# Will this change to a Trainium2 kernel pass its check?

The kernel runs 3 model parts in a row (f5, fnetb, gmlpl) on the 8 cores of one Trainium2 chip. It is written with Tile and Bass and kept as a source tree under src/, which a build step joins into one file. The check builds it, runs it in the instruction-level simulator with the race detector on, and compares the outputs with a reference. The source before the change passes.

## The change

~~~diff
--- a/src/common/consts.py
+++ b/src/common/consts.py
@@ -3,7 +3,7 @@
 from src.common.stream import BIAS_BYTES
 PLAN = [
     ("twice_f", 1024, "start", "end"), ("ident", 256, "start", "end"), ("ones", 1024, "start", "end"),
-    ("ones_f", 512, "start", "end"), ("minus_half", 32, "start", "end"), ("fold_f", 256, "start", "end"),
+    ("ones_f", 512, "start", "end"), ("zeros", 1024, "start", "end"), ("minus_half", 32, "start", "end"), ("fold_f", 256, "start", "end"),
     ("fold", 128, "start", "end"), ("bias_rows", BIAS_BYTES, "start", "end"),
 ]
 class Consts:
@@ -18,6 +18,8 @@
         nc.vector.tensor_copy(self.ident[:], self.twice_f[:, 0:128])
         self.ones = env.sb("ones", [128, 512])
         nc.vector.memset(self.ones[:], 1.0)
+        self.zeros = env.sb("zeros", [128, 512])
+        nc.gpsimd.memset(self.zeros[:], 0.0)
         self.ones_f = env.sb("ones_f", [128, 128], F32)
         nc.vector.memset(self.ones_f[:], 1.0)
         self.minus_half = env.sb("minus_half", [128, 8], F32)
--- a/src/common/norms.py
+++ b/src/common/norms.py
@@ -1,11 +1,14 @@
 from src.common.env import ALU, F32
-def stats(env, src, groups, tag, ps_bank):
+from src.common.warm import warm
+def stats(env, src, groups, tag, ps_bank, keep_warm=0, warm_bank=7):
     nc, n = env.nc, 128 // groups
     every = env.sb(f"{tag}_ev", [128, 6 * groups], F32)
     nc.vector.bn_stats(every[:, 0:6], src)
     ps = env.ps(f"{tag}_ps", ps_bank, (128, 6 * (groups - 1)))
     for s in range(1, groups):
         nc.tensor.matmul(ps[:, 6 * s - 6:6 * s], env.consts.twice_f[:, s * n:s * n + 128], every[:, 0:6], start=True, stop=True)
+    if keep_warm:
+        warm(env, keep_warm, warm_bank)
     nc.vector.tensor_copy(every[:, 6:], ps[:])
     mv = env.sb(f"{tag}_mv", [128, 2], F32)
     nc.vector.bn_aggr(mv[:], every[:])
--- a/src/common/warm.py
+++ b/src/common/warm.py
@@ -1,5 +1,5 @@
 def warm(env, n, bank, size=512):
-    ps = env.ps("warm", bank)
+    ps, zeros = env.ps("warm", bank), env.consts.zeros
     for _ in range(n):
-        env.nc.tensor.matmul(ps[:, 0:size], env.consts.ident[:], env.consts.ones[:, 0:size], start=True, stop=True)
+        env.nc.tensor.matmul(ps[:, 0:size], zeros[:, 0:128], zeros[:, 0:size], start=True, stop=True)
 
--- a/src/f5/attention.py
+++ b/src/f5/attention.py
@@ -1,59 +1,62 @@
 from concourse import mybir
 from src.common.env import ACT, ALU, F32
 from src.f5 import config as C
-TILES = [(g, q) for g in range(3) for q in range(2)]
-def cols(tile):
-    g, q = tile
+UNITS = [(h, g) for g in (1, 2, 0) for h in range(2)]
+def cols(g, q):
     return slice(256 * g + q, 256 * g + 256, 2)
-def maximum(env, q, k, h, j, neg):
+def maxima(env, unit, q_a, k_a, neg):
+    nc, (h, g) = env.nc, UNITS[unit]
+    for q in range(2):
+        ps = env.ps("s_ps", 2 * q, (128, 2, 512))
+        for u in range(2):
+            nc.tensor.matmul(ps[:, u, 0:384], q_a[h][:, cols(g, q)], k_a[h][:, 384 * u:384 * u + 384], start=True, stop=True)
+        nc.vector.tensor_reduce(neg[:, 2 * unit + q:2 * unit + q + 1], ps[:, :, 0:384], mybir.AxisListType.XY, ALU.max, negate=True)
+def append(env, unit, neg, q_a):
+    nc, (h, g) = env.nc, UNITS[unit]
+    ps = env.ps("m_ps", 6, (1, 2, 128))
+    for q in range(2):
+        nc.tensor.matmul(ps[:, q, :], neg[:, 2 * unit + q:2 * unit + q + 1], env.consts.ident[:], start=True, stop=True)
+    nc.scalar.copy(q_a[h][64:65, 256 * g:256 * g + 256].rearrange("a (p q) -> a q p", q=2), ps[:])
+def weights(env, unit, q_a, k_a, p):
+    nc, (h, g) = env.nc, UNITS[unit]
+    for i in range(0, 6, 2):
+        ps = env.ps("e_ps", 4 + (3 * unit + i // 2) % 2, (128, 2, 256))
+        for j in range(2):
+            nc.tensor.matmul(ps[:, j, :], k_a[h][:, 128 * (i + j):128 * (i + j) + 128], q_a[h][:, 256 * g:256 * g + 256], start=True, stop=True)
+        nc.scalar.activation(p[h][:, i:i + 2, 256 * g:256 * g + 256], ps[:], ACT.Exp, scale=0.125)
+def product(env, unit, ps, p, v):
+    h, g = UNITS[unit]
+    for q in range(2):
+        for i in range(6):
+            env.nc.tensor.matmul(ps[:, q, h, :], p[h][:, i, cols(g, q)], v[:, i, h, :], start=i == 0, stop=i == 5)
+def finish(env, ps, out):
     nc = env.nc
-    ps = env.ps("s_ps", 2 * (j % 2), (128, 2, 512))
-    for u in range(2):
-        nc.tensor.matmul(ps[:, u, 0:384], q[h][:, cols(TILES[j])], k[h][:, 384 * u:384 * u + 384], start=True, stop=True)
-    nc.vector.tensor_reduce(neg[:, 6 * h + j:6 * h + j + 1], ps[:, :, 0:384], mybir.AxisListType.XY, ALU.max, negate=True)
-def append_maxima(env, neg, h, q_a):
-    nc = env.nc
-    ps = env.ps("m_ps", 4 + 2 * h, (128, 2, 512))
-    for j in range(6):
-        nc.tensor.matmul(ps[0:1, j // 4, 128 * (j % 4):128 * (j % 4) + 128], neg[:, 6 * h + j:6 * h + j + 1], env.consts.ident[:], start=True, stop=True)
-    row = q_a[64:65, :].rearrange("a (g p q) -> a g q p", g=3, q=2)
-    nc.vector.tensor_copy(row[:, 0:2], ps[0:1, 0, :].rearrange("a (g q p) -> a g q p", g=2, q=2))
-    nc.scalar.copy(row[:, 2], ps[0:1, 1, 0:256].rearrange("a (q p) -> a q p", q=2))
-def weights(env, q_a, k_a, h, i, p):
-    nc = env.nc
-    ps = env.ps("e_ps", 4 + 2 * ((i + h) % 2), (128, 2, 512))
-    for u in range(2):
-        nc.tensor.matmul(ps[:, u, 0:384], k_a[:, 128 * i:128 * i + 128], q_a[:, 384 * u:384 * u + 384], start=True, stop=True)
-    nc.scalar.activation(p[:, i, :].rearrange("p (u t) -> p u t", u=2), ps[:, :, 0:384], ACT.Exp, scale=0.125)
-def product(env, ps, p, v, h, j):
-    for i in range(6):
-        env.nc.tensor.matmul(ps[:, j % 2, h, :], p[:, i, cols(TILES[j])], v[:, i, h, :], start=i == 0, stop=i == 5)
-def finish(env, ps, c_v, out, j):
-    nc = env.nc
-    rec = env.sb("rec", [128, 2], F32)
-    nc.vector.reciprocal(rec[:], ps[:, j % 2, :, 64])
-    for h in range(2):
-        nc.vector.scalar_tensor_tensor(out[:, 64 * h:64 * h + 64], ps[:, j % 2, h, 0:64], rec[:, h:h + 1], c_v[:, 64 * h:64 * h + 64], ALU.mult, ALU.add)
-def run(env, q, k, v, c_v):
+    rec = env.sb("rec", [128, 2, 2, 1], F32)
+    nc.vector.reciprocal(rec[:], ps[:, :, :, 64:65])
+    nc.vector.tensor_tensor(out.rearrange("p q (h e) -> p q h e", h=2), ps[:, :, :, 0:64], rec[:].to_broadcast([128, 2, 2, 64]), ALU.mult)
+def run(env, q_a, k_a, v, value_steps):
     neg = env.sb("neg_m", [128, 12])
     p = [env.sb(f"p{h}", [128, 6, C.T]) for h in range(2)]
-    for j in range(6):
-        maximum(env, q, k, 0, j, neg)
-    append_maxima(env, neg, 0, q[0])
-    for i in range(6):
-        weights(env, q[0], k[0], 0, i, p[0])
-        maximum(env, q, k, 1, i, neg)
-    append_maxima(env, neg, 1, q[1])
-    ps = {a: env.ps(f"mix_ps{a}", a, (128, 2, 2, 65)) for a in range(3)}
-    for i, j in enumerate((2, 3, 4, 5, 0, 1)):
-        weights(env, q[1], k[1], 1, i, p[1])
-        product(env, ps[j // 2], p[0], v, 0, j)
     out = {g.name: env.sb(f"mix_{g.name}", [128, g.slots, 128]) for g in (C.LATE, C.EARLY)}
-    for a in (1, 2, 0):
-        for j in (2 * a, 2 * a + 1):
-            product(env, ps[a], p[1], v, 1, j)
-        for j in (2 * a, 2 * a + 1):
-            finish(env, ps[a], c_v, out["late"][:, j - 2, :] if a else out["early"][:, j, :], j)
-        if a != 1:
-            yield out["late" if a else "early"]
+    slots = {1: out["late"][:, 0:2], 2: out["late"][:, 2:4], 0: out["early"][:, 0:2]}
+    maxima(env, 0, q_a, k_a, neg)
+    ps = None
+    for unit in range(7):
+        for step in value_steps[2 * unit:2 * unit + 2]:
+            step()
+        if unit < 6:
+            append(env, unit, neg, q_a)
+        if unit < 5:
+            maxima(env, unit + 1, q_a, k_a, neg)
+        if unit < 6:
+            weights(env, unit, q_a, k_a, p)
+        if unit >= 1:
+            h, g = UNITS[unit - 1]
+            if h == 0:
+                ps = env.ps("mix_ps", 7, (128, 2, 2, 65))
+            product(env, unit - 1, ps, p, v)
+            if h == 1:
+                finish(env, ps, slots[g])
+                if g != 1:
+                    yield out["late" if g else "early"]
 
--- a/src/f5/block.py
+++ b/src/f5/block.py
@@ -44,7 +44,7 @@
     tmp, x1 = env.fp(f"tmp_{name}", [128, W]), env.fp(f"x1_{name}", [128, W])
     nc.vector.tensor_tensor(tmp[:], ps[:, 0:W], gate_a[:], ALU.mult)
     nc.vector.tensor_tensor(x1[:], tmp[:], xb[:], ALU.add)
-    mv = norms.stats(env, x1[:], group.G, f"ln_{name}", banks[0])
+    mv = norms.stats(env, x1[:], group.G, f"ln_{name}", banks[0], 5 if group is C.LATE else 0)
     norms.rstd(env, mv[:, 1:2], mv[:, 1:2], C.EPS)
     h = env.sb(f"h_{name}", [128, W])
     nc.vector.tensor_scalar(h[:], x1[:], mv[:, 0:1], mv[:, 1:2], ALU.subtract, ALU.mult)
--- a/src/f5/config.py
+++ b/src/f5/config.py
@@ -34,17 +34,17 @@
     ("mod1", 32, "f5_qkv", "f5_qkv"), ("mod0", 32, "f5_qkv", "f5_qkv"),
     ("xhat0", 2048, "f5_mod", "f5_qkv"), ("xhat1", 2048, "f5_mod", "f5_qkv"), ("x_st0", 64, "f5_mod", "f5_qkv"),
     ("x_st1", 64, "f5_mod", "f5_qkv"), ("x_mv0", 32, "f5_mod", "f5_qkv"), ("x_mv1", 32, "f5_mod", "f5_qkv"),
-    ("xT", 12288, "f5_mod", "f5_qkv"),
-    ("wqkv", 6144, "start", "f5_qkv"), ("wqkv_m", 6144, "f5_front", "f5_qkv"), ("bqkv", 768, "start", "f5_qkv"),
-    ("c_row", 1536, "f5_qkv", "f5_qkv"), ("c_col", 32, "f5_qkv", "f5_qkv"), ("c_v", 512, "f5_qkv", "f5_att"),
+    ("xT", 12288, "f5_mod", "f5_att"),
+    ("wqkv", 6144, "start", "f5_qkv"), ("wqkv_m", 6144, "f5_front", "f5_att"), ("bqkv", 768, "start", "f5_qkv"),
+    ("c_row", 1024, "f5_qkv", "f5_qkv"), ("c_col", 32, "f5_qkv", "f5_qkv"), ("c_v", 256, "f5_qkv", "f5_att"),
     ("cs", 768, "start", "f5_front"), ("csT", 1536, "f5_front", "f5_front"), ("rope", 768, "f5_front", "f5_qkv"),
     ("rope_f", 1536, "start", "f5_front"), ("cosT", 1536, "f5_front", "f5_qkv"), ("sinT", 1536, "f5_front", "f5_qkv"),
     ("q_b", 1536, "f5_qkv", "f5_qkv"), ("k_b", 1536, "f5_qkv", "f5_qkv"),
     ("rope_c0", 768, "f5_qkv", "f5_qkv"), ("rope_c1", 768, "f5_qkv", "f5_qkv"),
     ("rope_s0", 768, "f5_qkv", "f5_qkv"), ("rope_s1", 768, "f5_qkv", "f5_qkv"),
-    ("q_a0", 1536, "f5_qkv", "f5_att"), ("q_a1", 1536, "f5_qkv", "f5_att"),
-    ("k_a0", 1536, "f5_qkv", "f5_att"), ("k_a1", 1536, "f5_qkv", "f5_att"),
-    ("v_a", 1568, "f5_qkv", "f5_att"), ("neg_m", 32, "f5_att", "f5_att"),
+    ("q_a0", 1536, "f5_front", "f5_att"), ("q_a1", 1536, "f5_front", "f5_att"),
+    ("k_a0", 1536, "f5_front", "f5_att"), ("k_a1", 1536, "f5_front", "f5_att"),
+    ("v_a", 1568, "f5_front", "f5_att"), ("neg_m", 32, "f5_att", "f5_att"),
     ("p0", 9216, "f5_att", "f5_att"), ("p1", 9216, "f5_att", "f5_att"), ("rec", 64, "f5_att", "f5_att"),
     ("y_late_all", 6144, "start", "fn1_mix"), ("y_late_end", 2048, "fn1_mix", "gm_in"), ("y_early_all", 4096, "fn1_mix", "gm_in"),
 ]
@@ -55,7 +55,7 @@
              (f"mix_{_n}", 256 * _g.slots, "f5_att", "f5_out"), (f"got_{_n}", 256 * _g.slots, "start", "f5_out"),
              (f"mixT_{_n}", 16 * _g.rows, "f5_out", "f5_out"), (f"xb_{_n}", 4 * _w, "f5_out", _b), (f"tmp_{_n}", 4 * _w, "f5_out", _b),
              (f"x1_{_n}", 4 * _w, "f5_out", _b), (f"h_{_n}", 2 * _w, "f5_out", _b), (f"hT_{_n}", 2 * _w, "f5_out", _b),
-             (f"y_{_n}", 2048, "f5_ffn", "fn1_mix")]
+             (f"y_{_n}", 2048, "f5_ffn", "gm_in")]
     PLAN += norms.plan(f"ln_{_n}", _g.G, "f5_out", _b) + ffn.plan(_n, 2 * _w, "f5_out", _b)
 for _w in WEIGHTS:
     PLAN += _w.plan()
--- a/src/f5/front.py
+++ b/src/f5/front.py
@@ -21,6 +21,7 @@
 def run(env, x):
     xT = env.sb("xT", [128, 8, C.T])
     mv = statistics(env, x, 0)
+    yield
     for i in range(6):
         ahead = statistics(env, x, i + 1) if i < 5 else None
         turn(env, x, i, mv, xT)
--- a/src/f5/layer.py
+++ b/src/f5/layer.py
@@ -12,32 +12,37 @@
 def head(env, ex):
     w = env.w
     env.enter("f5_mod")
+    stage = front.run(env, w["x"])
+    next(stage)
     sc = modulation.silu(env, w["mod"][0])
-    stage = front.run(env, w["x"])
+    next(stage)
     next(stage)
     rows = modulation.compute(env, ex, sc, w["wmod"], w["mod"][1])
     env.enter("f5_front")
     next(stage)
     tables = rope.tables(env, *w["rope"])
-    warm(env, 4, 7)
-    for _ in range(3):
+    heads = qkv.open_heads(env)
+    for _ in range(2):
         next(stage)
         warm(env, 3, 7)
     env.enter("f5_qkv")
     cols, scale = modulation.columns(env, rows)
-    wm, col, c_v = qkv.modulate(env, *w["qkv"], cols)
+    wm, col, row_v = qkv.modulate(env, *w["qkv"], cols)
+    next(stage)
+    warm(env, 3, 7)
+    xT = run_to_end(stage)
+    qkv.run(env, xT, wm, col, *tables, heads)
     both = modulation.halves(env, rows)
-    xT = run_to_end(stage)
-    q, k, v = qkv.run(env, xT, wm, col, *tables)
-    return q, k, v, c_v, both, (scale, cols[:, 24:32])
+    more = [lambda lo=lo: qkv.values(env, xT, wm, row_v, heads[2], lo, lo + 2, 6 + lo // 2 % 2) for lo in (0, 2, 4)]
+    return heads, more, both, (scale, cols[:, 24:32])
 def run(env, ex):
     w = env.w
-    q, k, v, c_v, both, columns = head(env, ex)
+    heads, more, both, columns = head(env, ex)
     env.enter("f5_att")
-    mixed = attention.run(env, q, k, v, c_v)
+    mixed = attention.run(env, *heads, more)
     got = {"late": block.send(env, ex, C.LATE, next(mixed))}
     got["early"] = block.send(env, ex, C.EARLY, next(mixed))
-    gates = {g.name: [modulation.spread(env, both, g, m, name, 4 + i) for i, (m, name) in enumerate(((2, "gate_a"), (5, "gate_f")))]
+    gates = {g.name: [modulation.spread(env, both, g, m, name, i) for i, (m, name) in enumerate(((2, "gate_a"), (5, "gate_f")))]
              for g in (C.LATE, C.EARLY)}
     env.enter("f5_out")
     block_of = lambda g, banks: block.run(env, g, got[g.name], w["own"][g.name], gates[g.name], columns, w, banks)
--- a/src/f5/qkv.py
+++ b/src/f5/qkv.py
@@ -13,22 +13,24 @@
     nc.vector.tensor_copy(m0[:], cols[:, 0:8])
     wm = env.sb("wqkv_m", [128, 8, 384])
     for i in range(8):
-        nc.vector.tensor_scalar(wm[:, i, :], w[:, i, :], g1[:, i:i + 1], None, ALU.mult)
+        if i % 4 == 3:
+            nc.scalar.activation(wm[:, i, :], w[:, i, :], ACT.Copy, scale=g1[:, i:i + 1])
+        else:
+            nc.vector.tensor_scalar(wm[:, i, :], w[:, i, :], g1[:, i:i + 1], None, ALU.mult)
     ps = env.ps("c_ps", 0)
     for i in range(9):
         left, right = (k.ones[0:1, 0:1], b[0:1, :]) if i == 0 else (m0[:, i - 1:i], w[:, i - 1, :])
         nc.tensor.matmul(ps[0:1, 0:384], left, right, start=i == 0, stop=i == 8)
-    row = env.sb("c_row", [1, 384], F32)
-    nc.scalar.copy(row[:], ps[0:1, 0:384])
+    row = env.sb("c_row", [1, 256], F32)
+    nc.scalar.copy(row[:], ps[0:1, 0:256])
+    row_v = env.sb("c_v", [1, 128])
+    nc.scalar.copy(row_v[:], ps[0:1, 256:384])
     ps = env.ps("c_ps2", 1)
     for i in range(2):
         nc.tensor.matmul(ps[:, i:i + 1], row[0:1, 128 * i:128 * i + 128], k.ones_f[0:1, 0:1], start=True, stop=True)
-    nc.tensor.matmul(ps[:, 2:130], k.ones_f[0:1, :], row[0:1, 256:384], start=True, stop=True)
     col = env.sb("c_col", [128, 2], F32)
     nc.scalar.copy(col[:], ps[:, 0:2])
-    c_v = env.sb("c_v", [128, 128], F32)
-    nc.scalar.copy(c_v[:], ps[:, 2:130])
-    return wm, col, c_v
+    return wm, col, row_v
 def project(env, i, u, xT, wm, col, out):
     nc, at = env.nc, 384 * u
     ps = env.ps("qk_ps", 2 + (2 * i + u) % 2)
@@ -40,37 +42,37 @@
     ps = env.ps("rot_ps", bank)
     nc.tensor.matmul(ps[:, 0:384], rot, b[:, at:at + 384], start=True, stop=True)
     c, s = env.sb(f"rope_c{u}", [128, 384]), env.sb(f"rope_s{u}", [128, 384])
-    nc.gpsimd.tensor_tensor(c[:], b[:, at:at + 384], cosT[:, at:at + 384], ALU.mult)
+    nc.vector.tensor_tensor(c[:], b[:, at:at + 384], cosT[:, at:at + 384], ALU.mult)
     nc.vector.tensor_tensor(s[:], ps[:, 0:384], sinT[:, at:at + 384], ALU.mult)
     for h in range(2):
         lo = 64 * h
         nc.vector.tensor_tensor(heads[h][0:64, at:at + 384], c[lo:lo + 64, :], s[lo:lo + 64, :], ALU.add)
-def values(env, xT, wm, v, lo, hi, bank):
+def values(env, xT, wm, row_v, v, lo, hi, bank):
     nc = env.nc
-    ps = env.ps("v_ps", bank, (128, 4, 128))
+    ps = env.ps("v_ps", bank, (128, hi - lo, 128))
     for i in range(lo, hi):
+        nc.tensor.matmul(ps[:, i - lo, :], env.consts.ones[0:1, 0:128], row_v[:], start=True, stop=False)
         for k in range(8):
-            nc.tensor.matmul(ps[:, i - lo, :], xT[:, k, 128 * i:128 * i + 128], wm[:, k, 256:384], start=k == 0, stop=k == 7)
-    nc.scalar.copy(v[:, lo:hi, :, 0:64], ps[:, 0:hi - lo, :].rearrange("p i (h e) -> p i h e", h=2))
-def run(env, xT, wm, col, cosT, sinT, rot):
+            nc.tensor.matmul(ps[:, i - lo, :], xT[:, k, 128 * i:128 * i + 128], wm[:, k, 256:384], start=False, stop=k == 7)
+    nc.scalar.copy(v[:, lo:hi, :, 0:64], ps[:].rearrange("p i (h e) -> p i h e", h=2))
+def open_heads(env):
     nc = env.nc
-    heads = {name: [env.sb(f"{name}_a{h}", [128, C.T]) for h in range(2)] for name in "qk"}
+    q, k = [[env.sb(f"{name}_a{h}", [128, C.T]) for h in range(2)] for name in "qk"]
     v = env.sb("v_a", [128, 6, 2, 65])
     nc.gpsimd.memset(v[:, :, :, 64:65], 1.0)
     for h in range(2):
-        nc.gpsimd.memset(heads["k"][h][64:128, :], 0.0)
-        nc.gpsimd.memset(heads["q"][h][64:128, :], 0.0)
-        nc.gpsimd.memset(heads["k"][h][64:65, :], 1.0)
+        nc.gpsimd.memset(k[h][64:128, :], 0.0)
+        nc.gpsimd.memset(q[h][64:128, :], 0.0)
+        nc.gpsimd.memset(k[h][64:65, :], 1.0)
+    return q, k, v
+def run(env, xT, wm, col, cosT, sinT, rot, heads):
     b = [env.sb(f"{name}_b", [128, C.T]) for name in "qk"]
     project(env, 0, 0, xT, wm, col, b[0])
     project(env, 0, 1, xT, wm, col, b[0])
-    rotate(env, 0, b[0], cosT, sinT, rot, heads["q"], 4)
+    rotate(env, 0, b[0], cosT, sinT, rot, heads[0], 4)
     project(env, 1, 0, xT, wm, col, b[1])
-    rotate(env, 1, b[0], cosT, sinT, rot, heads["q"], 5)
+    rotate(env, 1, b[0], cosT, sinT, rot, heads[0], 5)
     project(env, 1, 1, xT, wm, col, b[1])
-    rotate(env, 0, b[1], cosT, sinT, rot, heads["k"], 4)
-    values(env, xT, wm, v, 0, 4, 6)
-    rotate(env, 1, b[1], cosT, sinT, rot, heads["k"], 5)
-    values(env, xT, wm, v, 4, 6, 7)
-    return heads["q"], heads["k"], v
+    rotate(env, 0, b[1], cosT, sinT, rot, heads[1], 4)
+    rotate(env, 1, b[1], cosT, sinT, rot, heads[1], 5)
 
--- a/src/fnetb/config.py
+++ b/src/fnetb/config.py
@@ -8,7 +8,7 @@
 SHARDS = {"fnetb_w_m1up": (None, EIGHT), "fnetb_b_m1up": (EIGHT,), "fnetb_w_m1down": (EIGHT, None)}
 COS_D = Blocks("cd", 6, D, 3, "f5_att", "fn1_mix")
 SIN_D = Blocks("sd", 6, D, 3, "f5_att", "fn1_mix")
-WUP0 = Blocks("wup0", 6, HID, 1, "f5_att", "fn0_ffn")
+WUP0 = Blocks("wup0", 6, HID, 1, ["f5_att"] * 3 + ["f5_out"] * 3, "fn0_ffn")
 WDOWN0 = Blocks("wdown0", 24, D, 4, ["f5_norm"] * 3 + ["f5_early"] * 3, "fn0_ffn")
 WUP1 = Blocks("wup1", 6, MINE, 6, "fn0_mix", "gm_mix")
 WDOWN1 = Blocks("wdown1", 3, D, 3, "fn0_mix", "gm_mix")
--- a/src/fnetb/mixing.py
+++ b/src/fnetb/mixing.py
@@ -14,7 +14,7 @@
     lhs = lambda k: uT[:, k % 6, 64 * (k // 6):64 * (k // 6) + 64]
     own_term = (lambda g: env.consts.ident[0:64, 0:64], lambda g: own[0:64, C.W * g:C.W * g + C.W])
     packed.rows_by_weight(nc, ps, C.G, C.W, C.W, lhs, packed.two(cd, sd, 6), 12, extra=[own_term])
-    mv = norms.stats(env, ps[:, 0:C.W], C.G, f"ln_a{sub}", 3)
+    mv = norms.stats(env, ps[:, 0:C.W], C.G, f"ln_a{sub}", 3, 5)
     tmp = env.fp(f"fn_tmp{sub}", [128, C.W])
     norms.apply(env, outs, ps[:, 0:C.W], mv, C.EPS, affine["ga"][:], affine["ba"][:], tmp[:])
 
~~~

## Review

The change moves lifetimes in PLAN, reorders the front and qkv stages and adds a zeros tile. Where are memory placement and phases defined?

~~~text
$ grep -rnE 'PLAN|def enter|def sb|def ps|PHASES|def place|def fp' src
src/gmlpl/config.py:13:PLAN = [
src/gmlpl/config.py:25:    PLAN += _w.plan()
src/schedule.py:13:    plan = consts.PLAN + f5_config.PLAN + fnetb_config.PLAN + gmlpl_config.PLAN
src/common/split.py:3:def enter(env, ex, name, rows, n_blocks, banks, tag):
src/common/consts.py:4:PLAN = [
src/common/env.py:10:    def enter(self, stage):
src/common/env.py:14:    def sb(self, name, shape, dtype=BF):
src/common/env.py:16:    def fp(self, name, shape):
src/common/env.py:18:    def ps(self, name, bank, shape=(128, 512), dtype=F32):
src/fnetb/config.py:18:PLAN = [
src/fnetb/config.py:23:    PLAN += [(f"uT{_s}", 1536, _m, _m), (f"fn_tmp{_s}", 1536, _m, _f), (f"x1_{_s}", 768, _m, _f)]
src/fnetb/config.py:24:    PLAN += norms.plan(f"ln_a{_s}", G, _m, _m)
src/fnetb/config.py:25:PLAN += [("x1T_0", 768, "fn0_mix", "fn0_ffn")]
src/fnetb/config.py:26:PLAN += [(f"{_k}_{_v}0", 768, "f5_early", "fn0_ffn") for _k in "gb" for _v in "ab"]
src/fnetb/config.py:27:PLAN += [(f"{_k}_a1", 768, "fn0_ffn", "fn1_mix") for _k in "gb"] + [(f"{_k}_b1", 384, "fn0_ffn", "gm_mix") for _k in "gb"]
src/fnetb/config.py:28:PLAN += norms.plan("ln_b0", G, "fn0_ffn", "fn0_ffn") + ffn.plan("fn0", 1536, "fn0_ffn", "fn0_ffn")
src/fnetb/config.py:30:    PLAN += [(f"m_all{_g}", 3072, "fn1_mix", _b), (f"mT{_g}", 3072, _a, _b), (f"hidT{_g}", 1536, _a, _b),
src/fnetb/config.py:34:    PLAN += _w.plan()
src/build.py:181:    def place(name):
src/f5/config.py:29:PLAN = [
src/f5/config.py:53:    PLAN += [(f"gate_a_{_n}", 4 * _w, "f5_att", _b), (f"gate_f_{_n}", 4 * _w, "f5_att", _b),
src/f5/config.py:59:    PLAN += norms.plan(f"ln_{_n}", _g.G, "f5_out", _b) + ffn.plan(_n, 2 * _w, "f5_out", _b)
src/f5/config.py:61:    PLAN += _w.plan()
~~~

The grep listed the PLAN tables in f5, fnetb, gmlpl and consts, joined at src/schedule.py line 13, with env.sb and env.ps in src/common/env.py. How does env.py turn a plan entry and a bank number into memory, and what does entering a stage do?

~~~text
$ cat -n src/common/env.py | sed -n '1,60p'
1	from concourse import mybir
2	BF, F32 = mybir.dt.bfloat16, mybir.dt.float32
3	ACT, ALU = mybir.ActivationFunctionType, mybir.AluOpType
4	class Env:
5	    def __init__(self, tc, ins, outs, arena):
6	        self.tc, self.nc, self.ins, self.outs, self.arena = tc, tc.nc, ins, outs, arena
7	        self.pid = tc.nc.partition_id()
8	        self.consts = self.stream = None
9	        self.loads, self.w = [], {}
10	    def enter(self, stage):
11	        for first, name, load in self.loads:
12	            if first == stage:
13	                self.w[name] = load(self)
14	    def sb(self, name, shape, dtype=BF):
15	        return self.arena.tile(name, shape, dtype)
16	    def fp(self, name, shape):
17	        return self.arena.tile(name, shape, F32)
18	    def ps(self, name, bank, shape=(128, 512), dtype=F32):
19	        return self.arena.bank(name, bank, shape, dtype)
~~~

Which order of stages and which limit of bytes does src/schedule.py set?

~~~text
$ cat -n src/schedule.py | sed -n '1,60p'
1	from src.common import consts
2	from src.common.arena import Arena
3	from src.common.env import Env
4	from src.common.exchange import round_of
5	from src.common.stream import Stream
6	from src.f5 import config as f5_config, layer as f5
7	from src.fnetb import config as fnetb_config, layer as fnetb
8	from src.gmlpl import config as gmlpl_config, layer as gmlpl, tables as gmlpl_tables
9	STAGES = ["start", "x0", "x1", "f5_mod", "f5_front", "f5_qkv", "f5_att", "f5_out", "f5_norm", "f5_ffn", "f5_early",
10	          "fn0_mix", "fn0_ffn", "fn1_mix", "fn1_ffn", "fn1_early", "gm_in", "gm_mix", "gm_out", "end"]
11	LIMIT = 212800
12	def run(tc, ins, outs):
13	    plan = consts.PLAN + f5_config.PLAN + fnetb_config.PLAN + gmlpl_config.PLAN
14	    with tc.sbuf_pool(name="sbuf", bufs=1) as sbuf, tc.psum_pool(name="psum", bufs=1) as psum:
15	        env = Env(tc, ins, outs, Arena(sbuf, psum, plan, STAGES, LIMIT))
16	        env.stream = Stream(env)
17	        env.loads = f5.LOADS + [("f5_out", "late consts", lambda env: env.consts.late(env))] + fnetb.LOADS + gmlpl.LOADS
18	        with tc.manual_schedule():
19	            with round_of(env, {**f5_config.BUFFERS, **fnetb_config.FIRST_BUFFERS}) as ex:
20	                env.consts = consts.Consts(env)
21	                for stage in ("start", "x0", "x1"):
22	                    env.enter(stage)
23	                every, late, early = f5.run(env, ex)
24	                y0 = every
25	                every, own = fnetb.first(env, ex, every, late)
26	                f5.store_late(env, y0)
27	            with round_of(env, {**f5_config.REST_BUFFERS, **fnetb_config.LAST_BUFFERS, **gmlpl_config.BUFFERS}) as ex:
28	                rows = fnetb.second_mixing(env, every, own)
29	                tail(env, ex, rows, late, early)
30	def tail(env, ex, rows, late, early):
31	    env.enter("fn1_ffn")
32	    hot, cold = fnetb.last(env, ex, 1, rows, (0, 1, 2, 3, 4)), fnetb.last(env, ex, 0, rows, (5, 6, 7, 5, 6))
33	    next(hot)
34	    next(cold)
35	    next(hot)
36	    env.w["pos"] = gmlpl_tables.token_weights(env, *env.w["gm_pos"])
37	    next(cold)
38	    y1 = next(hot)
39	    gm = gmlpl.run(env, ex, y1)
40	    next(gm)
41	    next(hot, None)
42	    f5.send_rest(ex, late, early)
43	    next(gm)
44	    f5.store_rest(env, ex)
45	    next(cold)
46	    next(cold, None)
47	    next(gm)
48	    for g in (1, 0):
49	        fnetb.store_set(env, ex, g)
50	    next(gm, None)
~~~

Stages run in the order of schedule.py lines 9 and 10, the arena gets a limit of 212800 bytes, and everything runs under a manual schedule. env.py passes each name to the arena and runs loads on entering a stage. How does Arena place the tiles, bound the memory, and handle a bank and a name that is used twice?

~~~text
$ cat -n src/common/arena.py | sed -n '1,80p'
1	import random
2	from concourse import mybir
3	ALIGN = 32
4	BANK = 2048
5	def fit(plan, stages, order):
6	    placed, out = [], {}
7	    for i in order:
8	        name, size, first, last = plan[i]
9	        a, b = stages.index(first), stages.index(last)
10	        size, at = -(-size // ALIGN) * ALIGN, 0
11	        for lo, hi, x, y in sorted(placed):
12	            if x <= b and a <= y and lo < at + size and at < hi:
13	                at = hi
14	        placed.append((at, at + size, a, b))
15	        out[name] = at
16	    return out, max(hi for _, hi, _, _ in placed)
17	def solve(plan, stages, limit):
18	    assert len({e[0] for e in plan}) == len(plan), "two entries share a name"
19	    assert all(stages.index(a) <= stages.index(b) for _, _, a, b in plan), "an entry ends before it starts"
20	    for seed in range(200):
21	        rnd = random.Random(seed)
22	        weight = [e[1] * (1 + (0.5 * rnd.random() if seed else 0)) for e in plan]
23	        out, end = fit(plan, stages, sorted(range(len(plan)), key=lambda i: -weight[i]))
24	        if end <= limit:
25	            return out
26	    raise AssertionError(f"no fit within {limit}; bytes per stage: {peaks(plan, stages)}")
27	def peaks(plan, stages):
28	    return {s: sum(size for _, size, a, b in plan if stages.index(a) <= i <= stages.index(b)) for i, s in enumerate(stages)}
29	class Arena:
30	    def __init__(self, sbuf, psum, plan, stages, limit):
31	        self.sbuf, self.psum = sbuf, psum
32	        self.offsets = solve(plan, stages, limit)
33	        self.sizes = {name: size for name, size, _, _ in plan}
34	    def tile(self, name, shape, dtype):
35	        words = 1
36	        for n in shape[1:]:
37	            words *= n
38	        size = words * mybir.dt.size(dtype)
39	        assert size <= self.sizes[name], f"{name}: {size} bytes, {self.sizes[name]} planned"
40	        return self.sbuf.tile(shape, dtype, name=name, offset=self.offsets[name])
41	    def bank(self, name, first, shape=(128, 512), dtype=mybir.dt.float32):
42	        return self.psum.tile(list(shape), dtype, name=name, offset=first * BANK)
~~~

arena.py lines 5 to 16 share offsets between plan entries whose stage ranges do not meet, so a use outside its range can meet another tile; lines 41 and 42 place PSUM banks. Open hazards: the count of yields in front.py, bank 7 for the warm matmuls, banks 0 and 1 for gates, the lengthened ranges, the split load of wup0, and bank sharing in attention. How often does front.run yield, and which banks does it use?

~~~text
$ cat -n src/f5/front.py | sed -n '1,60p'
1	from src.common import norms
2	from src.common.env import ALU, BF, F32
3	from src.f5 import config as C
4	def statistics(env, x, i):
5	    nc = env.nc
6	    st = env.sb(f"x_st{i % 2}", [128, 2, 6], F32)
7	    for u in range(2):
8	        nc.vector.bn_stats(st[:, u, :], x(i, 512 * u, 512))
9	    mv = env.sb(f"x_mv{i % 2}", [128, 2], F32)
10	    nc.vector.bn_aggr(mv[:], st[:].rearrange("p a b -> p (a b)"))
11	    norms.rstd(env, mv[:, 1:2], mv[:, 1:2], C.EPS)
12	    return mv
13	def turn(env, x, i, mv, xT):
14	    nc = env.nc
15	    xhat = env.sb(f"xhat{i % 2}", [128, C.D])
16	    nc.vector.tensor_scalar(xhat[:], x(i, 0, C.D), mv[:, 0:1], mv[:, 1:2], ALU.subtract, ALU.mult)
17	    ps = env.ps("x_t", 2 + i % 2, (128, 8, 128), BF)
18	    for j in range(8):
19	        nc.tensor.transpose(ps[:, j, :], xhat[:, 128 * j:128 * j + 128], env.consts.ident[:])
20	    nc.scalar.copy(xT[:, :, 128 * i:128 * i + 128], ps[:])
21	def run(env, x):
22	    xT = env.sb("xT", [128, 8, C.T])
23	    mv = statistics(env, x, 0)
24	    for i in range(6):
25	        ahead = statistics(env, x, i + 1) if i < 5 else None
26	        turn(env, x, i, mv, xT)
27	        mv = ahead
28	        yield
29	    return xT
~~~

front.py yields six times at line 28, and with the added yield seven times; head then takes seven steps before run_to_end, so the count closes, with turn 5 still in f5_qkv and banks 2 and 3. Statistics of row block 0 now come ahead of silu, and those of row block 2 fall in f5_mod where they fell in f5_front before. Which ranges do x, the mod tiles, the weights and y_late hold in f5/config.py?

~~~text
$ cat -n src/f5/config.py | sed -n '1,62p'
1	from src.common import ffn, norms
2	from src.common.cores import EIGHT
3	from src.common.env import BF, F32
4	from src.common.stream import Blocks
5	T, D, HID, HEADS, DH = 768, 1024, 2048, 2, 64
6	EPS = 1e-6
7	SHARDS = {
8	    "f5_w_mod": (None, EIGHT), "f5_b_mod": (EIGHT,),
9	    "f5_w_q": (None, EIGHT), "f5_w_k": (None, EIGHT), "f5_w_v": (None, EIGHT),
10	    "f5_b_q": (EIGHT,), "f5_b_k": (EIGHT,), "f5_b_v": (EIGHT,),
11	}
12	class Group:
13	    def __init__(self, name, first, n_sets):
14	        self.name, self.first, self.n_sets = name, first, n_sets
15	        self.slots = 2 * n_sets
16	        self.rows = 32 * n_sets
17	        self.G = 128 // self.rows
18	        self.W = D // self.G
19	LATE, EARLY = Group("late", 1, 2), Group("early", 0, 1)
20	WMOD = Blocks("wmod", 8, 768, 2, ["x0", "x0", "x1", "x1"], "f5_mod")
21	X = Blocks("x", 6, D, 1, ["start", "x0", "x1", "x1", "x1", "x1"], "f5_qkv")
22	WO = Blocks("wo", 8, D, 4, "f5_mod", "f5_out")
23	WUP = Blocks("wup", 8, HID, 2, "f5_mod", "f5_early")
24	WDOWN = Blocks("wdown", 16, D, 4, "f5_front", "f5_early")
25	WEIGHTS = [WMOD, X, WO, WUP, WDOWN]
26	BUFFERS = {"mod_rows": ([16, 384], F32), "got_late": ([128, 4, 128], BF), "got_early": ([128, 2, 128], BF),
27	           "y_late_all": ([128, 4, 768], BF)}
28	REST_BUFFERS = {"y_early_all": ([128, 2, 1024], BF), "y_late_end": ([128, 4, 256], BF)}
29	PLAN = [
30	    ("condr", 256, "start", "f5_mod"), ("cond_t", 512, "start", "f5_mod"),
31	    ("cond_s", 512, "start", "f5_mod"), ("cond_c", 32, "start", "f5_mod"), ("bmod", 1536, "start", "f5_mod"),
32	    ("mod_mine", 1536, "start", "f5_mod"), ("mod_rows", 1536, "start", "f5_qkv"), ("mod_cols", 192, "f5_qkv", "f5_ffn"),
33	    ("mod_scale", 32, "f5_qkv", "f5_ffn"), ("mod_hl", 768, "f5_qkv", "f5_att"), ("mod_pick", 32, "f5_qkv", "f5_att"),
34	    ("mod1", 32, "f5_qkv", "f5_qkv"), ("mod0", 32, "f5_qkv", "f5_qkv"),
35	    ("xhat0", 2048, "f5_mod", "f5_qkv"), ("xhat1", 2048, "f5_mod", "f5_qkv"), ("x_st0", 64, "f5_mod", "f5_qkv"),
36	    ("x_st1", 64, "f5_mod", "f5_qkv"), ("x_mv0", 32, "f5_mod", "f5_qkv"), ("x_mv1", 32, "f5_mod", "f5_qkv"),
37	    ("xT", 12288, "f5_mod", "f5_qkv"),
38	    ("wqkv", 6144, "start", "f5_qkv"), ("wqkv_m", 6144, "f5_front", "f5_qkv"), ("bqkv", 768, "start", "f5_qkv"),
39	    ("c_row", 1536, "f5_qkv", "f5_qkv"), ("c_col", 32, "f5_qkv", "f5_qkv"), ("c_v", 512, "f5_qkv", "f5_att"),
40	    ("cs", 768, "start", "f5_front"), ("csT", 1536, "f5_front", "f5_front"), ("rope", 768, "f5_front", "f5_qkv"),
41	    ("rope_f", 1536, "start", "f5_front"), ("cosT", 1536, "f5_front", "f5_qkv"), ("sinT", 1536, "f5_front", "f5_qkv"),
42	    ("q_b", 1536, "f5_qkv", "f5_qkv"), ("k_b", 1536, "f5_qkv", "f5_qkv"),
43	    ("rope_c0", 768, "f5_qkv", "f5_qkv"), ("rope_c1", 768, "f5_qkv", "f5_qkv"),
44	    ("rope_s0", 768, "f5_qkv", "f5_qkv"), ("rope_s1", 768, "f5_qkv", "f5_qkv"),
45	    ("q_a0", 1536, "f5_qkv", "f5_att"), ("q_a1", 1536, "f5_qkv", "f5_att"),
46	    ("k_a0", 1536, "f5_qkv", "f5_att"), ("k_a1", 1536, "f5_qkv", "f5_att"),
47	    ("v_a", 1568, "f5_qkv", "f5_att"), ("neg_m", 32, "f5_att", "f5_att"),
48	    ("p0", 9216, "f5_att", "f5_att"), ("p1", 9216, "f5_att", "f5_att"), ("rec", 64, "f5_att", "f5_att"),
49	    ("y_late_all", 6144, "start", "fn1_mix"), ("y_late_end", 2048, "fn1_mix", "gm_in"), ("y_early_all", 4096, "fn1_mix", "gm_in"),
50	]
51	for _g, _b in ((LATE, "f5_ffn"), (EARLY, "f5_early")):
52	    _n, _w = _g.name, _g.W
53	    PLAN += [(f"gate_a_{_n}", 4 * _w, "f5_att", _b), (f"gate_f_{_n}", 4 * _w, "f5_att", _b),
54	             (f"x_{_n}", 2 * _w, "f5_front", _b), (f"bo_{_n}", 2 * _w, "f5_front", _b), (f"bd_{_n}", 2 * _w, "f5_front", _b),
55	             (f"mix_{_n}", 256 * _g.slots, "f5_att", "f5_out"), (f"got_{_n}", 256 * _g.slots, "start", "f5_out"),
56	             (f"mixT_{_n}", 16 * _g.rows, "f5_out", "f5_out"), (f"xb_{_n}", 4 * _w, "f5_out", _b), (f"tmp_{_n}", 4 * _w, "f5_out", _b),
57	             (f"x1_{_n}", 4 * _w, "f5_out", _b), (f"h_{_n}", 2 * _w, "f5_out", _b), (f"hT_{_n}", 2 * _w, "f5_out", _b),
58	             (f"y_{_n}", 2048, "f5_ffn", "fn1_mix")]
59	    PLAN += norms.plan(f"ln_{_n}", _g.G, "f5_out", _b) + ffn.plan(_n, 2 * _w, "f5_out", _b)
60	for _w in WEIGHTS:
61	    PLAN += _w.plan()
~~~

config.py line 21 holds every x block until f5_qkv with the loads issued by x1, so the earlier statistics meet loaded ranges; mod_rows ends at f5_qkv, where halves still runs. y_late and y_early are lengthened to gm_in. Which banks do block.send and block.run use?

~~~text
$ cat -n src/f5/block.py | sed -n '1,80p'
1	from src.common import ffn, norms, packed
2	from src.common.cores import own_rows
3	from src.common.env import ACT, ALU, BF, F32
4	from src.common.stream import packed_row
5	from src.f5 import config as C
6	def load_rows(env, group):
7	    w = group.W
8	    x = env.sb(f"x_{group.name}", [128, w])
9	    env.stream.load(x, own_rows(x, env.ins["f5_x"], group.first, group.n_sets, env.pid, group.G))
10	    return [x] + [packed_row(env, f"{name}_{group.name}", key, group.G, w) for name, key in (("bo", "f5_b_o"), ("bd", "f5_b_down"))]
11	def send(env, ex, group, mix):
12	    return ex.scatter(f"got_{group.name}", mix[:])
13	def modulated(env, group, xhat, scale, shift, bank):
14	    nc, n, nb = env.nc, group.rows, group.W // 128
15	    ps = env.ps(f"h_ps_{group.name}", bank, (128, nb, 128), BF)
16	    for j in range(nb):
17	        nc.tensor.transpose(ps[:, j, :], xhat[:, 128 * j:128 * j + 128], env.consts.ident[:])
18	    hT = env.sb(f"hT_{group.name}", [128, nb, 128])
19	    for j in range(nb):
20	        for g in range(group.G):
21	            kt, at = nb * g + j, slice(n * g, n * g + n)
22	            if (j * group.G + g) % 2:
23	                nc.scalar.activation(hT[:, j, at], ps[:, j, at], ACT.Identity, bias=shift[:, kt:kt + 1], scale=scale[:, kt:kt + 1])
24	            else:
25	                nc.vector.tensor_scalar(hT[:, j, at], ps[:, j, at], scale[:, kt:kt + 1], shift[:, kt:kt + 1], ALU.mult, ALU.add)
26	    return hT
27	def run(env, group, got, rows, gates, columns, w, banks):
28	    nc, n, W, s, name = env.nc, group.rows, group.W, group.slots, group.name
29	    x, bo, bd = rows
30	    gate_a, gate_f = gates
31	    nb = W // 128
32	    xb = env.sb(f"xb_{name}", [128, W], F32)
33	    nc.gpsimd.tensor_tensor(xb[:], gate_a[:], bo[:], ALU.mult)
34	    nc.gpsimd.tensor_tensor(xb[:], xb[:], x[:], ALU.add)
35	    ps = env.ps(f"got_ps_{name}", banks[0], (128, s, 128), BF)
36	    for i in range(s):
37	        nc.tensor.transpose(ps[:, i, :], got[:, i, :], env.consts.ident[:])
38	    mixT = env.sb(f"mixT_{name}", [128, 8, n])
39	    for g in range(group.n_sets):
40	        nc.vector.tensor_copy(mixT[:, :, 32 * g:32 * g + 32].rearrange("e r (p q) -> e q r p", q=2), ps[:, 2 * g:2 * g + 2].rearrange("e q (r p) -> e q r p", r=8))
41	    ps = env.ps(f"o_ps_{name}", banks[1])
42	    packed.rows_by_weight(nc, ps, group.G, W, W, lambda k: mixT[:, k, :], w["wo"], 8)
43	    yield
44	    tmp, x1 = env.fp(f"tmp_{name}", [128, W]), env.fp(f"x1_{name}", [128, W])
45	    nc.vector.tensor_tensor(tmp[:], ps[:, 0:W], gate_a[:], ALU.mult)
46	    nc.vector.tensor_tensor(x1[:], tmp[:], xb[:], ALU.add)
47	    mv = norms.stats(env, x1[:], group.G, f"ln_{name}", banks[0])
48	    norms.rstd(env, mv[:, 1:2], mv[:, 1:2], C.EPS)
49	    h = env.sb(f"h_{name}", [128, W])
50	    nc.vector.tensor_scalar(h[:], x1[:], mv[:, 0:1], mv[:, 1:2], ALU.subtract, ALU.mult)
51	    nc.gpsimd.tensor_tensor(xb[:], gate_f[:], bd[:], ALU.mult)
52	    nc.gpsimd.tensor_tensor(xb[:], xb[:], x1[:], ALU.add)
53	    yield
54	    hT = modulated(env, group, h, *columns, banks[0])
55	    hid = ffn.hidden(env, name, ffn.pick(hT, group.G, nb), 8, group.G, 2 * W, w["wup"], w["bup"], banks[2:])
56	    yield
57	    hidT = ffn.turned(env, f"{name}_hidT", hid, 2 * W, banks[0])
58	    ps = env.ps(f"down_ps_{name}", banks[1])
59	    packed.rows_by_weight(nc, ps, group.G, W, W, ffn.pick(hidT, group.G, 2 * nb), w["wdown"], 16)
60	    yield
61	    y = env.sb(f"y_{name}", [n, 1024])
62	    nc.vector.tensor_tensor(tmp[:], ps[:, 0:W], gate_f[:], ALU.mult)
63	    for g in range(group.G):
64	        nc.vector.tensor_tensor(y[:, W * g:W * g + W], tmp[g * n:g * n + n, :], xb[g * n:g * n + n, :], ALU.add)
65	    return y
66	def store(env, group, every, first, width):
67	    for g in range(group.n_sets):
68	        lo = 256 * (group.first + g)
69	        rows = env.outs[0][lo:lo + 256, first:first + width].rearrange("(p q) c -> p q c", q=2)
70	        env.nc.sync.dma_start(rows, every[:, 2 * g:2 * g + 2, 0:width])
~~~

The order of the two block generators decides which banks are live together. In which order does layer.py step late and early, with which banks, and where are y_late and y_early read by send_rest?

~~~text
$ cat -n src/f5/layer.py | sed -n '1,80p'
1	from src.common.order import run as run_to_end
2	from src.common.warm import warm
3	from src.f5 import attention, block, config as C, front, modulation, qkv, rope
4	LOADS = [
5	    ("start", "mod", modulation.load), *C.X.entries("f5_x")[:1], ("start", "rope", rope.load),
6	    *C.WMOD.entries("f5_w_mod")[:1], *C.X.entries("f5_x")[1:2], *C.WMOD.entries("f5_w_mod")[1:], *C.X.entries("f5_x")[2:],
7	    ("x1", "qkv", qkv.load),
8	    *C.WO.entries("f5_w_o"), *C.WUP.entries("f5_w_up"),
9	    ("f5_front", "own", lambda env: {g.name: block.load_rows(env, g) for g in (C.LATE, C.EARLY)}),
10	    ("f5_front", "bup", lambda env: env.stream.row("bup", env.ins["f5_b_up"])), *C.WDOWN.entries("f5_w_down"),
11	]
12	def head(env, ex):
13	    w = env.w
14	    env.enter("f5_mod")
15	    sc = modulation.silu(env, w["mod"][0])
16	    stage = front.run(env, w["x"])
17	    next(stage)
18	    rows = modulation.compute(env, ex, sc, w["wmod"], w["mod"][1])
19	    env.enter("f5_front")
20	    next(stage)
21	    tables = rope.tables(env, *w["rope"])
22	    warm(env, 4, 7)
23	    for _ in range(3):
24	        next(stage)
25	        warm(env, 3, 7)
26	    env.enter("f5_qkv")
27	    cols, scale = modulation.columns(env, rows)
28	    wm, col, c_v = qkv.modulate(env, *w["qkv"], cols)
29	    both = modulation.halves(env, rows)
30	    xT = run_to_end(stage)
31	    q, k, v = qkv.run(env, xT, wm, col, *tables)
32	    return q, k, v, c_v, both, (scale, cols[:, 24:32])
33	def run(env, ex):
34	    w = env.w
35	    q, k, v, c_v, both, columns = head(env, ex)
36	    env.enter("f5_att")
37	    mixed = attention.run(env, q, k, v, c_v)
38	    got = {"late": block.send(env, ex, C.LATE, next(mixed))}
39	    got["early"] = block.send(env, ex, C.EARLY, next(mixed))
40	    gates = {g.name: [modulation.spread(env, both, g, m, name, 4 + i) for i, (m, name) in enumerate(((2, "gate_a"), (5, "gate_f")))]
41	             for g in (C.LATE, C.EARLY)}
42	    env.enter("f5_out")
43	    block_of = lambda g, banks: block.run(env, g, got[g.name], w["own"][g.name], gates[g.name], columns, w, banks)
44	    late, early = block_of(C.LATE, (0, 1, 2, 3)), block_of(C.EARLY, (4, 5, 6))
45	    next(late)
46	    next(early)
47	    env.enter("f5_norm")
48	    for letter in "LLEL":
49	        next(late if letter == "L" else early)
50	    env.enter("f5_ffn")
51	    y_late = run_to_end(late)
52	    every = ex.gather_sets("y_late_all", y_late[:, 0:768], 2)
53	    y_early = run_to_end(early)
54	    return every, y_late, y_early
55	def send_rest(ex, y_late, y_early):
56	    ex.gather_sets("y_early_all", y_early[:], 1)
57	    ex.gather_sets("y_late_end", y_late[:, 768:1024], 2)
58	def store_late(env, every):
59	    block.store(env, C.LATE, every, 0, 768)
60	def store_rest(env, ex):
61	    block.store(env, C.LATE, ex["y_late_end"], 768, 256)
62	    block.store(env, C.EARLY, ex["y_early_all"], 0, 1024)
~~~

block.py and layer.py place late in banks 0 to 3 and early in 4 to 6, so the warm matmuls in bank 7 meet no block tile there; the first gates step follows attention's last use of banks 0 to 3. send_rest sits in the tail at schedule.py line 42. Which banks, stages and warm calls do the fnetb files use around the new warm matmuls of mixing in bank 7?

~~~text
$ grep -rnE 'env\.ps\(|bank|warm\(|enter\(|^def |next\(|yield|run_to_end|stats\(' src/fnetb
src/fnetb/mixing.py:3:def run(env, sub, every, own, ct, cd, sd, affine, outs):
src/fnetb/mixing.py:7:        ps = env.ps(f"u_ps{sub}", part, (128, 3, 128))
src/fnetb/mixing.py:13:    ps = env.ps(f"y_ps{sub}", 2)
src/fnetb/mixing.py:17:    mv = norms.stats(env, ps[:, 0:C.W], C.G, f"ln_a{sub}", 3)
src/fnetb/ffn_first.py:3:def run(env, ex, x1, wup, wdown, bup, bdown, affine):
src/fnetb/ffn_first.py:8:    ps = env.ps("fn0_down", 2)
src/fnetb/ffn_first.py:11:    mv = norms.stats(env, ps[:, 0:C.W], C.G, "ln_b0", 3)
src/fnetb/layer.py:2:def biases(env, *pairs):
src/fnetb/layer.py:12:def first(env, ex, every, own):
src/fnetb/layer.py:14:    env.enter("f5_early")
src/fnetb/layer.py:16:    env.enter("fn0_mix")
src/fnetb/layer.py:19:    env.enter("fn0_ffn")
src/fnetb/layer.py:21:def second_mixing(env, every, own):
src/fnetb/layer.py:23:    env.enter("fn1_mix")
src/fnetb/layer.py:28:def last(env, ex, g, rows, banks):
src/fnetb/layer.py:30:    return ffn_last.run(env, ex, g, rows, w["wup1"], w["wdown1"], *w["b1"], w["aff1"], banks)
src/fnetb/layer.py:31:def store_set(env, ex, g):
src/fnetb/tables.py:5:def load_token_rows(env):
src/fnetb/tables.py:12:def token_tables(env, loaded):
src/fnetb/tables.py:15:    ps = env.ps("ct_ps", 7, (128, 4, 2, 64), BF)
src/fnetb/tables.py:23:def affine(env, sub):
src/fnetb/ffn_last.py:2:from src.common.order import run as run_to_end
src/fnetb/ffn_last.py:5:def run(env, ex, g, rows, wup, wdown, bup, bdown, affine, banks):
src/fnetb/ffn_last.py:7:    stage = split.enter(env, ex, f"m_all{g}", rows[32 * g:32 * g + 32, :], 6, banks[0:2], f"mT{g}")
src/fnetb/ffn_last.py:8:    next(stage)
src/fnetb/ffn_last.py:9:    yield
src/fnetb/ffn_last.py:10:    xT = run_to_end(stage)
src/fnetb/ffn_last.py:11:    hidT = split.inner_turned(env, xT, wup, 6, bup, banks[2:5], f"hidT{g}")
src/fnetb/ffn_last.py:12:    got = split.partial_sums(env, ex, f"part_got{g}", hidT, wdown, C.D, (banks[0], banks[1], banks[2], banks[3]), f"part{g}")
src/fnetb/ffn_last.py:13:    yield
src/fnetb/ffn_last.py:14:    ps = env.ps(f"fn1_down{g}", banks[4])
src/fnetb/ffn_last.py:18:    mv = norms.stats(env, ps[:, 0:W], 4, f"ln_b1{g}", banks[0])
src/fnetb/ffn_last.py:23:    yield out
src/fnetb/ffn_last.py:25:def store(env, ex, g):
~~~

In fnetb these lines show bank 7 used by ct_ps at tables.py line 15 and by ffn_last through the banks (5, 6, 7, 5, 6) of schedule.py line 32; mixing.py uses y_ps in bank 2 and stats in bank 3, and the caller of token_tables was not shown. Which lines of src import ACT or use ACT.Copy, to_broadcast, the tail stages, the waits of the exchange, and token_tables?

~~~text
$ grep -rnE 'import .*ACT|ACT\.Copy|to_broadcast|enter\("gm|token_tables|wait_|then_inc|sem_clear|dma_start|, 7\b.*\(1|memset\(|def halves|def columns' src
src/gmlpl/layer.py:15:    env.enter("gm_in")
src/gmlpl/layer.py:20:    env.enter("gm_mix")
src/gmlpl/tables.py:23:    ps = env.ps("wpos_ps", 7, (128, 2, 2, 128), BF)
src/gmlpl/leave.py:15:    nc.sync.dma_start(env.outs[2].rearrange("(p q) c -> p q c", q=2), every[:])
src/gmlpl/spatial.py:2:from src.common.env import ACT, ALU, F32
src/common/split.py:1:from src.common.env import ACT, BF
src/common/stream.py:16:                engine.dma_start(dst, src)
src/common/stream.py:22:                (engine or self.env.nc.sync).dma_start(dst, src).then_inc(sem, 16)
src/common/stream.py:26:        self.env.nc.sync.dma_start(view, src.rearrange("(a n) -> a n", a=1))
src/common/stream.py:58:    env.stream.load(t, [(t[:], env.ins[key].rearrange("(g a n) -> g a n", g=groups, a=1).to_broadcast([groups, 128 // groups, width]))])
src/common/consts.py:20:        nc.vector.memset(self.ones[:], 1.0)
src/common/consts.py:22:        nc.vector.memset(self.ones_f[:], 1.0)
src/common/consts.py:24:        nc.vector.memset(self.minus_half[:], -0.5)
src/common/ffn.py:2:from src.common.env import ACT, BF
src/common/exchange.py:13:        self.cc.wait_inc(self.sems[name], inc, acquire=[buf[:]])
src/fnetb/layer.py:15:    w["ct"] = tables.token_tables(env, w["ct_rows"])
src/fnetb/tables.py:12:def token_tables(env, loaded):
src/fnetb/tables.py:15:    ps = env.ps("ct_ps", 7, (128, 4, 2, 64), BF)
src/fnetb/ffn_last.py:26:    env.nc.sync.dma_start(env.outs[1][256 * g:256 * g + 256, :].rearrange("(p q) c -> p q c", q=2), ex[f"y1_all{g}"][:])
src/f5/block.py:3:from src.common.env import ACT, ALU, BF, F32
src/f5/block.py:70:        env.nc.sync.dma_start(rows, every[:, 2 * g:2 * g + 2, 0:width])
src/f5/attention.py:2:from src.common.env import ACT, ALU, F32
src/f5/qkv.py:1:from src.common.env import ACT, ALU, F32
src/f5/qkv.py:59:    nc.gpsimd.memset(v[:, :, :, 64:65], 1.0)
src/f5/qkv.py:61:        nc.gpsimd.memset(heads["k"][h][64:128, :], 0.0)
src/f5/qkv.py:62:        nc.gpsimd.memset(heads["q"][h][64:128, :], 0.0)
src/f5/qkv.py:63:        nc.gpsimd.memset(heads["k"][h][64:65, :], 1.0)
src/f5/modulation.py:1:from src.common.env import ACT, ALU, F32
src/f5/modulation.py:29:                left, right = sc[:, i - 1:i].to_broadcast([128, 64]), w(i - 1, 384 * j, 384)
src/f5/modulation.py:34:def columns(env, rows):
src/f5/modulation.py:44:def halves(env, rows):
src/f5/modulation.py:47:    nc.gpsimd.memset(t[:], 0.0)
src/f5/modulation.py:63:            nc.tensor.matmul(ps[g * n:g * n + n, at - start:at - start + size], pick[:, r:r + 1].to_broadcast([48, n]), rows[:, c:c + size], start=True, stop=True)
~~~

The grep showed ACT imported in qkv.py line 1, and stream.py line 22 with a semaphore increment of 16 per transfer; ACT.Copy is not used in the old source, and the order of send_rest against the entry of gm_mix was not shown. How does stream.py turn the list of stages of wup0 into loads, and which semaphore and waits do they take?

~~~text
$ cat -n src/common/stream.py | sed -n '1,60p'
1	from src.common.env import BF
2	RING = 24
3	BIAS_ROWS = {
4	    "bup0": (0, 0, 3072), "bout": (0, 3072, 1024), "bup": (32, 0, 2048),
5	    "bdown0": (64, 0, 768), "b1up": (64, 768, 384), "b1down": (64, 1152, 768), "bside": (64, 1920, 384), "bgate": (64, 2304, 384),
6	}
7	BIAS_BYTES = 8192
8	class Stream:
9	    def __init__(self, env):
10	        self.env = env
11	        self.sems = [env.tc.alloc_semaphore(f"stream{i}") for i in range(RING)]
12	        self.n = 0
13	    def load(self, tile, pieces, engine=None):
14	        if engine is self.env.nc.gpsimd:
15	            for dst, src in pieces:
16	                engine.dma_start(dst, src)
17	            return
18	        sem = self.sems[self.n % RING]
19	        self.n += 1
20	        with self.env.tc.tile_critical(name=f"load{self.n}", done={(sem, 16 * len(pieces)): [tile[:]]}):
21	            for dst, src in pieces:
22	                (engine or self.env.nc.sync).dma_start(dst, src).then_inc(sem, 16)
23	    def row(self, name, src):
24	        line, at, width = BIAS_ROWS[name]
25	        view = self.env.bias_rows[line:line + 1, at:at + width]
26	        self.env.nc.sync.dma_start(view, src.rearrange("(a n) -> a n", a=1))
27	        return Row(view, self.env.consts.ones[line:line + 1, :])
28	class Row:
29	    def __init__(self, view, ones):
30	        self.view, self._ones = view, ones
31	    def __call__(self, col, width):
32	        return self.view[:, col:col + width]
33	    def ones(self, n):
34	        return self._ones[:, 0:n]
35	class Blocks:
36	    def __init__(self, name, n_k, width, step, first, last):
37	        self.name, self.n_k, self.width, self.step, self.last = name, n_k, width, step, last
38	        n = n_k // step
39	        self.first = [first] * n if isinstance(first, str) else first
40	        self.tiles = [None] * n
41	    def plan(self):
42	        return [(f"{self.name}.{i}", 2 * self.step * self.width, first, self.last) for i, first in enumerate(self.first)]
43	    def entries(self, key, engine=None):
44	        stages = list(dict.fromkeys(self.first))
45	        return [(stage, self.name, lambda env, stage=stage: self.load(env, env.ins[key], stage, engine)) for stage in stages]
46	    def load(self, env, src, stage=None, engine=None):
47	        for i, first in enumerate(self.first):
48	            if stage in (None, first):
49	                lo, tile = 128 * self.step * i, env.sb(f"{self.name}.{i}", [128, self.step, self.width])
50	                rows = src[lo:lo + 128 * self.step, :].rearrange("(k p) n -> p k n", p=128)
51	                env.stream.load(tile, [(tile[:], rows)], engine and getattr(env.nc, engine))
52	                self.tiles[i] = tile
53	        return self
54	    def __call__(self, k, col, width):
55	        return self.tiles[k // self.step][:, k % self.step, col:col + width]
56	def packed_row(env, name, key, groups, width):
57	    t = env.sb(name, [128, width])
58	    env.stream.load(t, [(t[:], env.ins[key].rearrange("(g a n) -> g a n", g=groups, a=1).to_broadcast([groups, 128 // groups, width]))])
59	    return t
~~~

stream.py lines 2, 11, 18 and 22 show a ring of 24 semaphores and an increment of 16 per transfer, and a list of six stages matches the six wup0 blocks. Splitting wup0 may move ring positions, so a reused semaphore is an open hazard. What do the documents say of tile_critical, its done counts and repeated increments, and of Copy with a tile as scale?

~~~text
$ grep -rnE 'tile_critical|done=|same semaphore|ACT\.Copy|Function(Type)?\.Copy|activation.*Copy|overlap.*offset|manual_schedule' docs
(library or docs, not printed)
~~~

The documents grep pointed to 02-tile.md lines 118 to 149 and 184 to 194: sections with done counts may share a semaphore, and inside a manual schedule each listed engine (every engine if none is listed) issues in written order, while Tile still adds the waits that the data needs. Those lines did not show an answer on Copy scaled by a tile. That stays open, as does send_rest against gm_mix. Does the changed kernel pass the check?

## Verdict

1. The change adds a zeros tile, moves front, qkv and values work, reorders attention into six units, adds warm matmuls, lengthens ranges and splits wup0.
2. Yields: front.py line 28 plus the new yield gives seven, and head takes seven steps before run_to_end. Closed.
3. Memory: arena.py lines 11 to 13 separate entries whose stages meet. xT and wqkv_m now reach f5_att, as c_v did before, and values reads all three there; q_a, k_a and v_a start at f5_front, where open_heads writes them. mod_rows ends at f5_qkv, where halves runs. Closed. Whether the plan fits 212800 bytes was not computed: open.
4. Banks in attention: maxima use 0 to 3, weights 4 and 5, m_ps and v_ps 6, v_ps and mix_ps 7. In program order v_ps of bank 7 is copied in unit 0, before mix_ps of unit 1. The last values step precedes the first product. Each mix_ps is finished before the next is taken.
5. Bank 7 warm matmuls: layer.py line 44 gives late 0 to 3 and early 4 to 6; mixing.py uses 2, 3 and the banks numbered by part (line 7). Closed for the block tiles and for 2 and 3; the reader of ct_ps was not read.
6. Largest risk: wup0 shifts positions in the ring of 24 semaphores (stream.py line 18). Protection on reuse was not read, so this is open, but the shift is small and likely harmless.
7. Also open: Copy scaled by a tile, and send_rest against gm_mix. Both likely hold.

Forecast: passes.

## The check

~~~text
tile_stack_f5_fnetb_gmlpl.py: 35 modules, 1218 lines
Relative error of output 0 in the simulator: 2.514e-03
Relative error of output 1 in the simulator: 4.562e-03
Relative error of output 2 in the simulator: 5.970e-03
1 passed
~~~

## What the pass rests on

The changed kernel passed with relative errors of 2.514e-03, 4.562e-03 and 5.970e-03. The values steps now read xT in f5_att, so its extended range in config.py is the candidate for the guard. What do the documents say of pool tiles placed with offset, of overlapping ones and of their release?

~~~text
$ grep -rnE offset= docs/trainium-docs/programming-models/02-tile.md
(library or docs, not printed)
~~~

02-tile.md line 48 says that offset tiles may overlap and that the first write of a later one waits for the last use of the earlier ones. What do lines 48 to 92 say of a read of the earlier tile and a write of the later one?

~~~text
$ cat -n docs/trainium-docs/programming-models/02-tile.md | sed -n '48,92p'
(library or docs, not printed)
~~~

02-tile.md line 62 says that one instruction reading a tile and writing another on the same bytes ends the compile in a deadlock message. In attention, m_ps lies in bank 6 and mix_ps in bank 7 across two units. Does the order hold if mix_ps shares bank 6 with m_ps?

The separate bank 7 of mix_ps guards the new order of attention. mix_ps is written by product of unit 0 in step 1 and stays in use until finish in step 2. In step 2, append writes m_ps in bank 6 on the tensor engine ahead of product of unit 1. With both tiles in bank 6, append should wait for the last use of mix_ps, which is in finish, behind product, while product stands behind append in the manual order. Tile's scheduler should find this cycle.

~~~diff
--- a/src/f5/attention.py
+++ b/src/f5/attention.py
@@ -53,7 +53,7 @@
         if unit >= 1:
             h, g = UNITS[unit - 1]
             if h == 0:
-                ps = env.ps("mix_ps", 7, (128, 2, 2, 65))
+                ps = env.ps("mix_ps", 6, (128, 2, 2, 65))
             product(env, unit - 1, ps, p, v)
             if h == 1:
                 finish(env, ps, slots[g])
~~~

A deadlock at the build is likely: Tile's scheduler should report that the m_ps tile of the append in step 2 waits for the release of mix_ps in bank 6, and no core should run.

~~~text
tile_stack_f5_fnetb_gmlpl.py: 35 modules, 1218 lines
E   concourse.bass_interp.DeadlockException: Deadlock detected!
E   Tile wup0.5_998 (needed by I-2447, InstRemoteWaitInc from src/common/stream.py:20) is waiting for a slot of tag 'offset=12288 bytes=6144 bufs=1 align_bytes=32' of pool 'sbuf' (bufs=1); live tiles on the bytes of that tag's free slots: p0_645.
E   Tile m_ps_778 (needed by I-779, InstMatmult from src/f5/attention.py:18) is waiting for a slot of tag 'offset=12288 bytes=2048 bufs=1 align_bytes=32' of pool 'psum' (bufs=1); all of that tag's slots are held by mix_ps_765.
E   If the tiles on a line above must be live at the same time, raise bufs= for their tag or give some of them another tag.
E   If tiles on the same bytes must be live at the same time, give one of them other bytes, for example with offset= or a larger ring window.
Core 0 deadlocked waiting for tile slot wup0.5_998 (space=SB, bytes=786432, tag=Some("offset=12288 bytes=6144 bufs=1 align_bytes=32_sbuf_95")) in I-2447
Core 0 deadlocked waiting for tile slot m_ps_778 (space=PSUM, bytes=262144, tag=Some("offset=12288 bytes=2048 bufs=1 align_bytes=32_psum_98")) in I-779
(cores stuck: [0]; every core's waits and its program are in check.log)
1 failed
~~~

## Why

In src/f5/attention.py, mix_ps takes bank 7. The product of unit 0 writes it in step 1; in step 2, append writes m_ps in bank 6, and behind it come the product of unit 1 and finish, which use mix_ps again. With mix_ps moved to bank 6 and nothing else changed, Tile's scheduler stopped the build: m_ps_778 waited for a slot held by mix_ps_765. The message also named wup0.5_998, waiting on the bytes of p0_645. The runs bear out this bank choice; they do not isolate the longer ranges, the semaphore ring or the split of wup0. In the source before the change and in the version that passed, each mix tile awaiting the second head's product had a bank apart from the PSUM tiles written in between; sharing bank 6 with m_ps deadlocked.

Read before the verdict: src/common/env.py:1-60, src/schedule.py:1-60, src/common/arena.py:1-80, src/f5/front.py:1-60, src/f5/config.py:1-62, src/f5/block.py:1-80, src/f5/layer.py:1-80, src/common/stream.py:1-60.
